# Will this change to a Trainium2 kernel pass its check?

The kernel runs 3 model parts in a row (gemma270, modernb, openelm) on the 8 cores of one Trainium2 chip. It is written with Tile and Bass and kept as a source tree under src/, which a build step joins into one file. The check builds it, runs it in the instruction-level simulator with the race detector on, and compares the outputs with a reference. The source before the change passes.

## The change

~~~diff
--- a/src/common/arena.py
+++ b/src/common/arena.py
@@ -3,10 +3,10 @@
 WIDTH = {F32: 4, BF16: 2}
 P = 128
 MAP = {
-    "const": (0, 5 * 1024),
-    "wire": (5 * 1024, 32 * 1024),
-    "work": (37 * 1024, 47 * 1024),
-    "side": (84 * 1024, 14 * 1024),
+    "const": (0, 4 * 1024),
+    "wire": (4 * 1024, 32 * 1024),
+    "work": (36 * 1024, 44 * 1024),
+    "side": (80 * 1024, 18 * 1024),
     "cache": (98 * 1024, 10 * 1024),
     "ring": (108 * 1024, 99 * 1024 + 512),
 }
--- a/src/common/matrices.py
+++ b/src/common/matrices.py
@@ -4,8 +4,8 @@
 class Matrices:
     def __init__(self, k):
         put = k.arena.shelf["const"].put
-        self.raw = k.arena.shelf["side"].put("c_square", [P, 3 * P], F32)
-        self.block, self.turn, self.swap = (put("c_" + n, [P, P]) for n in ("block", "turn", "swap"))
+        self.raw = k.arena.shelf["side"].put("c_square", [P, 4 * P], F32)
+        self.block, self.turn, self.swap, self.fold = (put("c_" + n, [P, P]) for n in ("block", "turn", "swap", "fold"))
 def load(k):
     with Section(k, "matrices") as s:
         s.load(k.nc.sync.dma_start(k.sq.raw[:], k.nc.inline_tensor(tables.square(), name="t_square")[:, :]))
@@ -13,7 +13,7 @@
 def build(k):
     nc, m = k.nc, k.sq
     with Section(k, "matrices_cast") as s:
-        for i, dst in enumerate((m.block, m.turn, m.swap)):
+        for i, dst in enumerate((m.block, m.turn, m.swap, m.fold)):
             s.pool(nc.gpsimd.tensor_copy(dst[:], m.raw[:, P * i : P * i + P]))
-        s.ends(pool=[m.raw, m.block, m.turn, m.swap])
+        s.ends(pool=[m.raw, m.block, m.turn, m.swap, m.fold])
 
--- a/src/common/tables.py
+++ b/src/common/tables.py
@@ -7,7 +7,8 @@
     low = n[n % 64 < 32]
     turn[low + 32, low] = -1.0
     turn[low, low + 32] = 1.0
-    return np.concatenate([block, turn, np.eye(128)[(n + 64) % 128]], axis=1).astype(np.float32)
+    swap = np.eye(128)[(n + 64) % 128]
+    return np.concatenate([block, turn, swap, swap + np.eye(128)], axis=1).astype(np.float32)
 def gemma_keys():
     c, r, p = np.meshgrid(np.arange(2), np.arange(8), np.arange(16), indexing="ij")
     return (128 * c + 16 * (p // 2) + 2 * r + p % 2).reshape(1, 256).astype(np.float32)
--- a/src/gemma/plan.py
+++ b/src/gemma/plan.py
@@ -27,7 +27,7 @@
         self.y = work("g_y" + s, [P, CH, n], F32)
         self.h = work("g_h" + s, [P, CH, n])
         self.x = work("g_x" + s, [P, CH, n], F32)
-        self.rows = work("g_rows" + s, [n, D])
+        self.rows = shelf.arena.shelf["side"].put("g_rows" + s, [n, D])
         back = shelf.at
         self.qg = work("g_qg" + s, [P, HALVES, HEADS, n])
         self.qsq = work("g_qsq" + s, [P, HALVES, n // 32, HEADS, 32])
--- a/src/modernb/enter.py
+++ b/src/modernb/enter.py
@@ -56,14 +56,15 @@
         for ch in range(5):
             mm = nc.tensor.transpose(flat[:, ch, :], pl.odd[:, ch, :], k.c.ident())
         s.wait(nc.vector, s.pe(mm))
-        s.dve(nc.vector.tensor_copy(pl.hand[:].rearrange("p (d c) -> p d c", c=5), flat.rearrange("p c d -> p d c")))
+        s.wait(nc.vector, s.dve(nc.vector.tensor_copy(pl.hand[:, :640].rearrange("p (d c) -> p d c", c=5), flat.rearrange("p c d -> p d c"))))
+        s.dve(nc.vector.tensor_copy(pl.hand[:, 640:], pl.hand[:, :128]))
         s.ends(pe=[pl.odd, k.c.eye, bank], dve=[pl.hand, bank])
 def receive(k):
     pl, pattern, sizes = k.m, "R (S a) f -> S (a R) f", {"a": ROWS_EACH}
     k.x.scatter(
         "hand",
-        (pl.own[:, :640], pl.hand[8:72, :], pattern, sizes),
-        (pl.halo[:64, :640], pl.hand[0:64, :], pattern, sizes),
-        (pl.halo[64:, :640], pl.hand[16:80, :], pattern, sizes),
+        (pl.own[:], pl.hand[8:72, :], pattern, sizes),
+        (pl.halo[:64, :], pl.hand[0:64, :], pattern, sizes),
+        (pl.halo[64:, :], pl.hand[16:80, :], pattern, sizes),
     )
 
--- a/src/modernb/norm.py
+++ b/src/modernb/norm.py
@@ -8,7 +8,6 @@
     nc, pl, c = k.nc, k.m, k.c
     x, stat, flat, h, bank = pl.own if n == OWN else pl.halo, pl.stat[n], pl.flat[n], pl.h[n], k.arena.bank[NORM[n]]
     with Section(k, f"m_norm{n}") as s:
-        s.wait(nc.vector, s.dve(nc.vector.tensor_copy(x[:, 640:], x[:, :128])))
         for i in range(2):
             last = s.dve(nc.vector.bn_stats(stat[:, 6 * i : 6 * i + 6], x[:, 384 * i : 384 * i + 384]))
         s.wait(nc.vector, last)
--- a/src/modernb/plan.py
+++ b/src/modernb/plan.py
@@ -7,7 +7,7 @@
         k.arena.shelf["work"].reopen()
         work, side, const, wire = (k.arena.shelf[n].put for n in ("work", "side", "const", "wire"))
         self.odd = side("m_odd", [P, 5, 80])
-        self.hand = side("m_hand", [80, 640])
+        self.hand = side("m_hand", [80, D])
         self.own, self.halo = wire("m_own", [OWN, D]), wire("m_halo", [HALO, D])
         self.turns = {OWN: side("m_turns_own", [OWN, 2, P]), HALO: side("m_turns_halo", [HALO, 2, P])}
         self.cos, self.sin = side("m_cos", [P, ALL]), side("m_sin", [P, ALL])
--- a/src/openelm/attn.py
+++ b/src/openelm/attn.py
@@ -11,11 +11,12 @@
     bp, bt, bm = (k.arena.bank[i] for i in (SCORE, TOP, SPREAD))
     with Section(k, "e_soft") as s:
         ps, turned, spread = wide(bp, [PAIRS, KT, 4])[:N], half(bt, [N])[:COLS], wide(bm, [COLS])[:N]
-        nc.tensor.matmul(wide(bp, [KT * COLS])[:N], pl.tail[:, :N], pl.tail[:, 128:], start=True, stop=False)
+        every = wide(bp, [PAIRS, KT, 4])
+        nc.tensor.matmul(wide(bp, [KT * COLS]), pl.tail[:, :128], pl.tail[:, 128:], start=True, stop=False)
         for i in range(PAIRS):
             q2 = pl.q2[:, i // KV, i % KV].rearrange("p u h -> p (u h)")
             for t in range(KT // 2):
-                mm = nc.tensor.matmul(ps[:, i, 2 * t : 2 * t + 2, :], pl.keys[:, i, t, :], q2, start=False, stop=i == PAIRS - 1 and t == KT // 2 - 1)
+                mm = nc.tensor.matmul(every[:, i, 2 * t : 2 * t + 2, :], pl.keys[:, i, t, :], q2, start=False, stop=i == PAIRS - 1 and t == KT // 2 - 1)
         s.wait(nc.vector, s.pe(mm))
         s.wait(nc.tensor, s.dve(nc.vector.tensor_reduce(pl.top[:].rearrange("p (i h) -> p i h", h=4), ps.rearrange("p i t h -> p i h t"), AX.X, ALU.max)))
         s.wait(nc.vector, s.pe(nc.tensor.transpose(turned, pl.top[:], c.ident(N))))
@@ -28,25 +29,31 @@
         s.act(nc.scalar.activation(pl.p[:], pl.soft[:], ACT.Exp))
         s.ends(pe=[pl.tail, pl.keys, pl.q2, pl.top, pl.diag, c.eye, c.ones, bp, bt, bm], dve=[pl.top, pl.m, pl.diag, pl.low, pl.soft, c.eye, bp, bt, bm], act=[pl.soft, pl.p])
 def mix(k, w):
-    nc, pl, c = k.nc, k.e, k.c
+    nc, pl, c, fold = k.nc, k.e, k.c, k.sq.fold
     bt, bm, bb = (k.arena.bank[i] for i in (TOTAL, MIX, BOTH))
     with Section(k, "e_mix") as s:
-        total, pm, both = wide(bt, [PAIRS, 4])[:64], wide(bm, [OWN, KV, 4])[:64], wide(bb, [KV, 2, OWN])
+        total, pm, both = wide(bt, [PAIRS, 4]), wide(bm, [OWN, KV, 2, 4]), wide(bb, [KV, 2, OWN])
         for t in range(KT):
-            mm = nc.tensor.matmul(total, c.ones[:N, :64], pl.p[:, :, t, :], start=t == 0, stop=t == KT - 1)
+            mm = nc.tensor.matmul(total, c.ones[:N, :], pl.p[:, :, t, :], start=t == 0, stop=t == KT - 1)
         s.wait(nc.vector, s.pe(mm))
         inverted = s.dve(nc.vector.reciprocal(pl.inv[:], total.rearrange("p i h -> p (i h)")))
         for i in range(PAIRS):
-            for t in range(KT):
-                n = ROWS + (t == KT - 1)
-                mm = nc.tensor.matmul(pm[:, i // KV, i % KV, :], w.vals[:n, i, 64 * t : 64 * t + 64], pl.p[:n, i, t, :], start=t == 0, stop=t == KT - 1)
+            for t in range(KT // 2):
+                n = ROWS + (t == KT // 2 - 1)
+                p = pl.p[:n, i, 2 * t : 2 * t + 2, :].rearrange("p u h -> p (u h)")
+                out = pm[:, i // KV, i % KV].rearrange("p u h -> p (u h)")
+                mm = nc.tensor.matmul(out, w.vals[:n, i, 128 * t : 128 * t + 128], p, start=t == 0, stop=t == KT // 2 - 1)
         s.wait(nc.vector, inverted, s.pe(mm))
-        s.wait(nc.tensor, s.dve(nc.vector.tensor_tensor(pl.head[:], pm, pl.inv[:].rearrange("p (b k h) -> p b k h", b=OWN, k=KV), ALU.mult)))
-        for odd, matrix in ((0, c.eye[:64, :]), (1, k.sq.swap[:64, :])):
+        inv = pl.inv[:].rearrange("p (b k h) -> p b k h", b=OWN, k=KV)
+        for u, part in enumerate((slice(0, 64), slice(64, 128))):
+            normed = s.dve(nc.vector.tensor_tensor(pl.head[part], pm[part, :, :, u, :], inv[part], ALU.mult))
+        s.wait(nc.tensor, normed)
+        for odd in range(2):
+            part = slice(64 * odd, 64 * odd + 64)
             for kv in range(KV):
                 src = pl.head[:, :, kv, odd::2].rearrange("p b t -> p t b")
-                mm = nc.tensor.matmul(both[:, kv], matrix, src, start=odd == 0 and kv == 0, stop=odd == 1 and kv == KV - 1)
+                mm = nc.tensor.matmul(both[part, kv], fold[:, part], src, start=True, stop=True)
         s.wait(nc.vector, s.pe(mm))
         s.dve(nc.vector.tensor_copy(pl.mix[:].rearrange("p (k t) b -> p k t b", k=KV), both))
-        s.ends(pe=[c.ones, c.eye, k.sq.swap, pl.p, w.vals, pl.head, bt, bm, bb], dve=[pl.inv, pl.head, pl.mix, bt, bm, bb])
+        s.ends(pe=[c.ones, fold, pl.p, w.vals, pl.head, bt, bm, bb], dve=[pl.inv, pl.head, pl.mix, bt, bm, bb])
 
--- a/src/openelm/cache.py
+++ b/src/openelm/cache.py
@@ -23,8 +23,9 @@
         nc.gpsimd.tensor_copy(pl.pick[:], pl.raw[:, 480 : 480 + OWN])
         nc.gpsimd.tensor_copy(pl.tail[:], pl.raw[:1, :416])
         nc.gpsimd.memset(pl.q2[:], 0.0)
+        nc.gpsimd.memset(pl.hid[:], 0.0)
         s.pool(nc.gpsimd.memset(pl.keys[:, :, :, ROWS:], 0.0))
-        s.ends(pool=[pl.raw, pl.pick, pl.tail, pl.q2, pl.keys])
+        s.ends(pool=[pl.raw, pl.pick, pl.tail, pl.q2, pl.hid, pl.keys])
 def angles(k, bank):
     nc, pl, bank = k.nc, k.e, k.arena.bank[bank]
     with Section(k, "e_angles") as s:
--- a/src/openelm/config.py
+++ b/src/openelm/config.py
@@ -5,7 +5,7 @@
 ROWS, KT = 120, 8
 PAIRS = OWN * KV
 COLS = PAIRS * 4
-HT, HP = 4, 112
+HIDDEN, HT = 448, 4
 SENT = CH * OWN // 2 + CH * OWN
 EPS = 1e-6
 CACHE = (6, 7)
--- a/src/openelm/mlp.py
+++ b/src/openelm/mlp.py
@@ -1,8 +1,8 @@
 from concourse import mybir
-from src.common.arena import BF16, half, wide
+from src.common.arena import BF16, P, half, wide
 from src.common.gains import columns
 from src.common.order import Section
-from src.openelm.config import ALL, CH, DOWN, EACH, FINAL, GATE, HP, HT, OWN, SUM
+from src.openelm.config import ALL, CH, DOWN, EACH, FINAL, GATE, HIDDEN, HT, OWN, SUM
 ACT = mybir.ActivationFunctionType
 ALU = mybir.AluOpType
 def gate(k, w):
@@ -10,16 +10,20 @@
     banks = [k.arena.bank[i] for i in GATE]
     with Section(k, "e_gate") as s:
         nc.scalar.preload_act_table_set("silu_and_others")
-        pg, pu = (wide(b, [HT, ALL])[:HP] for b in banks)
+        pg, pu = (wide(b, [HT, ALL]) for b in banks)
         h = pl.every[:, :, : CH * OWN // 2].bitcast(BF16)
         for dst, wt in ((pg, w.gate), (pu, w.up)):
             for i in range(HT):
+                at = min(P * i, HIDDEN - P)
                 for ch in range(CH):
-                    mm = nc.tensor.matmul(dst[:, i, :], wt[:, ch, i::HT], h[:, :, OWN * ch : OWN * ch + OWN], start=ch == 0, stop=ch == CH - 1)
+                    mm = nc.tensor.matmul(dst[:, i, :], wt[:, ch, at : at + P], h[:, :, OWN * ch : OWN * ch + OWN], start=ch == 0, stop=ch == CH - 1)
             if wt is w.gate:
                 s.wait(nc.scalar, s.pe(mm))
         s.wait(nc.vector, s.pe(mm), s.act(nc.scalar.activation(pl.gate[:], pg, ACT.Silu)))
-        s.dve(nc.vector.tensor_tensor(pl.hid[:], pl.gate[:], pu, ALU.mult))
+        full = HIDDEN // P
+        nc.vector.tensor_tensor(pl.hid[:, :full, :], pl.gate[:, :full, :], pu[:, :full, :], ALU.mult)
+        new = slice(P - HIDDEN % P, P)
+        s.dve(nc.vector.tensor_tensor(pl.hid[new, full, :], pl.gate[new, full, :], pu[new, full, :], ALU.mult))
         s.ends(pe=[w.gate, w.up, pl.every, *banks], act=[pl.gate, banks[0]], dve=[pl.gate, pl.hid, banks[1]])
 def down(k, w):
     nc, pl, bank = k.nc, k.e, k.arena.bank[DOWN]
@@ -27,10 +31,11 @@
         y = wide(bank, [CH, ALL])
         for m in range(CH):
             for i in range(HT):
-                mm = nc.tensor.matmul(y[:, m, :], w.down[:, i, columns(m, EACH)], pl.hid[:, i, :], start=i == 0, stop=i == HT - 1)
+                wt = (w.down[:, i] if i < HT - 1 else w.down2[:, 0])[:, columns(m, EACH)]
+                mm = nc.tensor.matmul(y[:, m, :], wt, pl.hid[:, i, :], start=i == 0, stop=i == HT - 1)
         s.wait(nc.vector, s.pe(mm))
         s.dve(nc.vector.tensor_copy(pl.part[:].rearrange("p (c b) -> p c b", b=ALL), y))
-        s.ends(pe=[w.down, pl.hid, bank], dve=[pl.part, bank])
+        s.ends(pe=[w.down, w.down2, pl.hid, bank], dve=[pl.part, bank])
 def total(k):
     nc, pl, c = k.nc, k.e, k.c
     bs, *banks = (k.arena.bank[i] for i in (SUM, *FINAL))
--- a/src/openelm/plan.py
+++ b/src/openelm/plan.py
@@ -1,7 +1,7 @@
 from src.common.arena import F32, P
 from src.common.gains import Gains
-from src.common.stream import blocks, grouped, groups, packed
-from src.openelm.config import ALL, CH, COLS, D, EACH, HP, HT, KT, KV, NT, OWN, PAIRS, QT, ROWS, SENT
+from src.common.stream import blocks, grouped, groups
+from src.openelm.config import ALL, CH, COLS, D, EACH, HIDDEN, HT, KT, KV, NT, OWN, PAIRS, QT, ROWS, SENT
 class Plan:
     def __init__(self, k):
         wire, work, side, const = (k.arena.shelf[n].put for n in ("wire", "work", "side", "const"))
@@ -15,7 +15,7 @@
         self.qnorm = Gains(k, "e_qnorm", ["openelm_g_qn"], P, 1, 0.0, 8.0 * 0.125, "cache")
         self.knorm = Gains(k, "e_knorm", ["openelm_g_kn"], P, 1, 0.0, 8.0, "cache")
         k.arena.shelf["cache"].reopen()
-        self.keys = k.arena.shelf["cache"].put("e_keys", [P, PAIRS, KT // 2, ROWS + 1])
+        self.keys = k.arena.shelf["cache"].put("e_keys", [P, PAIRS, KT // 2, P])
         self.q2 = side("e_q2", [P, OWN, KV, 2, 4])
         self.last = wire("e_last", [ALL, 768])
         k.arena.shelf["work"].reopen()
@@ -26,20 +26,21 @@
         self.h = work("e_h", [P, CH, OWN])
         self.qk, self.qksq, self.q = (work("e_" + n, [P, NT, OWN]) for n in ("qk", "qksq", "q"))
         self.rqk, self.qt, self.qu = (work("e_" + n, [P, NT, OWN], F32) for n in ("rqk", "qt", "qu"))
-        self.v = work("e_v", [OWN, KV * 64])
+        self.v = work("e_v", [OWN, KV, 2, 64])
         self.top = work("e_top", [ROWS + 1, COLS])
         self.m = work("e_m", [COLS, 1], F32)
         self.diag = work("e_diag", [COLS, COLS])
         self.low = work("e_low", [ROWS + 1, COLS], F32)
         self.soft = work("e_soft", [ROWS + 1, PAIRS, KT, 4], F32)
         self.p = work("e_p", [ROWS + 1, PAIRS, KT, 4])
-        self.inv = work("e_inv", [64, COLS], F32)
-        self.head = work("e_head", [64, OWN, KV, 4])
+        self.inv = work("e_inv", [P, COLS], F32)
+        self.head = work("e_head", [P, OWN, KV, 4])
         self.mix = work("e_mix", [P, QT, OWN])
         self.x1 = work("e_x1", [P, CH, OWN], F32)
         self.send = work("e_send", [P, SENT], F32)
         self.every = wire("e_every", [P, 8, SENT], F32)
-        self.gate, self.hid = (work("e_" + n, [HP, HT, ALL]) for n in ("gate", "hid"))
+        self.gate = work("e_gate", [P, HT, ALL])
+        self.hid = side("e_hid", [P, HT, ALL])
         self.part = work("e_part", [P, CH * ALL])
         self.parts = wire("e_parts", [P, 8, CH * ALL])
         self.y = work("e_y", [P, CH, ALL])
@@ -55,6 +56,8 @@
             return plan("e_w" + n, [P, CH, width], groups(ins["openelm_w_" + n][:, :], EACH), view=grouped(EACH))
         self.q, self.k, self.v = rows("q", 768), rows("k", 192), rows("v", 192)
         self.o = plan("e_wo", [P, QT, D], blocks(ins["openelm_w_o"][:, :]))
-        self.gate, self.up = rows("gate", HT * HP), rows("up", HT * HP)
-        self.down = plan("e_wdown", [HP, HT, D], packed(ins["openelm_w_down"][:, :], HP))
+        self.gate, self.up = rows("gate", HIDDEN), rows("up", HIDDEN)
+        down = ins["openelm_w_down"]
+        self.down = plan("e_wdown", [P, HT - 1, D], blocks(down[: P * (HT - 1), :]))
+        self.down2 = plan("e_wdown2", [P, 1, D], blocks(down[HIDDEN - P :, :]))
 
--- a/src/openelm/qkv.py
+++ b/src/openelm/qkv.py
@@ -33,11 +33,12 @@
         for ch in range(CH):
             mm = nc.tensor.matmul(pv, pl.h[:, ch, :], w.v[:, ch, :], start=ch == 0, stop=ch == CH - 1)
         s.wait(nc.scalar, s.pe(mm))
-        valued = s.act(nc.scalar.activation(pl.v[:], pv, ACT.Copy))
-        new = w.vals[ROWS : ROWS + 1].rearrange("p (b k) (t d) -> p b k t d", k=KV, d=64)[:, :, :, KT - 1, :]
+        twice = pv.rearrange("p (k d) -> p k d", k=KV).unsqueeze(2).broadcast_to([OWN, KV, 2, 64])
+        valued = s.act(nc.scalar.activation(pl.v[:], twice, ACT.Copy))
+        new = w.vals[ROWS : ROWS + 1].rearrange("p (b k) e -> p b k e", k=KV)[:, :, :, 64 * KT - 128 :]
         s.wait(nc.sync, valued)
         for b in range(OWN):
-            s.load(nc.sync.dma_start(new[:, b], pl.v[b : b + 1, :].rearrange("p (k d) -> p k d", d=64)))
+            s.load(nc.sync.dma_start(new[:, b], pl.v[b : b + 1].rearrange("p k u d -> p k (u d)")))
         for i in range(NT):
             wt, at = (w.q, 128 * i) if i < QT else (w.k, 64 * (i - QT))
             for ch in range(CH):
--- a/src/schedule.py
+++ b/src/schedule.py
@@ -50,18 +50,16 @@
     cache.small(k)
     consts.build(k)
     nc.scalar.preload_act_table_set("natural_log_exp_and_others")
-    load.enter(k, pl.tok[A])
-    gains.turn(k, pl.norm, bank[6])
-    norm.pre(k, "g0", pl.tok[A], (ENTER[A][2], 0), pl.norm[0])
-    load.angles(k, pl.tok[A])
-    gains.turn(k, pl.knorm, bank[6])
-    gains.turn(k, pl.qnorm, bank[7])
+    for g in GROUPS:
+        load.enter(k, pl.tok[g])
+    gains.turn(k, pl.norm, bank[2])
+    for g in GROUPS:
+        norm.pre(k, "g0", pl.tok[g], (ENTER[g][2], 0), pl.norm[0])
+    for g in GROUPS:
+        load.angles(k, pl.tok[g])
+    gains.turn(k, pl.knorm, bank[0])
+    gains.turn(k, pl.qnorm, bank[5])
     load.mask(k)
-def enter_b(k):
-    pl = k.g
-    load.enter(k, pl.tok[B])
-    norm.pre(k, "g0", pl.tok[B], (ENTER[B][2], 0), pl.norm[0])
-    load.angles(k, pl.tok[B])
 def constants(k):
     bank = k.arena.bank
     matrices.build(k)
@@ -75,8 +73,6 @@
     nc, pl, w = k.nc, k.g, k.gw[l]
     a, b = (pl.tok[g] for g in GROUPS)
     for t in (a, b):
-        if l == 0 and t is b:
-            enter_b(k)
         kv.project(k, l, t, w)
         k.x.gather(
             f"g{l}{t.g.name}",
@@ -143,6 +139,9 @@
     enter.pick(k, b, 40, 32)
     enter.hand(k, 4)
     enter.receive(k)
+    for tokens, bank in ((a, 5), (b, 6)):
+        rows.turn(k, tokens, bank)
+        k.x.gather("y0" + tokens.g.name, (k.g.y0[:, tokens.g.first : tokens.g.first + tokens.n, :], tokens.rows[:], "R p f -> S R p f", {}))
     k.stream.send(behind=[k.m.own, k.m.halo])
     m_norm.center(k, HALO)
     m_norm.center(k, OWN)
@@ -152,15 +151,6 @@
     m_qkv.values(k, w)
     k.stream.free(w.k, w.q, w.v)
     k.stream.send()
-    landing = k.g.y0
-    for t, bank in ((a, 5), (b, 6)):
-        g = t.g
-        rows.turn(k, t, bank)
-        k.x.gather("y0" + g.name, (landing[:, g.first : g.first + g.n, :], t.rows[:], "R p f -> S R p f", {}))
-        first, end = g.first // 2, (g.first + g.n) // 2
-        for r in range(8):
-            dst = k.outs[0][:, :].rearrange("(i r q) d -> r i q d", r=8, q=2)[r, first:end]
-            nc.sync.dma_start(dst, landing[r, g.first : g.first + g.n, :].rearrange("(i q) d -> i q d", q=2))
     m_attn.score(k)
     m_attn.turn(k)
     m_attn.mix(k)
@@ -170,9 +160,16 @@
     m_mlp.gate(k, w)
     k.stream.free(w.gate, w.up)
     k.stream.send()
+    store_y0(k)
     m_mlp.down(k, w)
     k.stream.free(w.down)
     k.stream.send()
+def store_y0(k):
+    for g in GROUPS:
+        first, end = g.first // 2, (g.first + g.n) // 2
+        for r in range(8):
+            dst = k.outs[0][:, :].rearrange("(i r q) d -> r i q d", r=8, q=2)[r, first:end]
+            k.nc.sync.dma_start(dst, k.g.y0[r, g.first : g.first + g.n, :].rearrange("(i q) d -> i q d", q=2))
 def openelm(k):
     nc, pl, w = k.nc, k.e, k.ew
     k.x.scatter("last", (pl.last[:], k.m.rows[40:, :], "R (S b) f -> S (b R) f", {"b": 3}))
~~~

## Review

The change moves shelf borders, tiles between shelves, and reorders enter_b, y0 gather and stores. How does arena.py place tiles in a shelf, what does reopen do, and does it check overlap or overflow?

~~~text
$ cat -n src/common/arena.py | sed -n '1,59p'
1	from concourse import mybir
2	F32, BF16 = mybir.dt.float32, mybir.dt.bfloat16
3	WIDTH = {F32: 4, BF16: 2}
4	P = 128
5	MAP = {
6	    "const": (0, 5 * 1024),
7	    "wire": (5 * 1024, 32 * 1024),
8	    "work": (37 * 1024, 47 * 1024),
9	    "side": (84 * 1024, 14 * 1024),
10	    "cache": (98 * 1024, 10 * 1024),
11	    "ring": (108 * 1024, 99 * 1024 + 512),
12	}
13	PSUM = (2, 2, 1, 1, 1, 1)
14	class Shelf:
15	    def __init__(self, arena, name):
16	        self.arena, self.name = arena, name
17	        first, size = MAP[name]
18	        self.first, self.at, self.end = arena.base + first, arena.base + first, arena.base + first + size
19	    def reopen(self):
20	        self.at = self.first
21	    def put(self, name, shape, dtype=BF16):
22	        size = WIDTH[dtype]
23	        for n in shape[1:]:
24	            size *= n
25	        here = self.at
26	        self.at = here + (size + 31) // 32 * 32
27	        assert self.at <= self.end, f"shelf {self.name} is full at {name}: {self.at - self.end} bytes over"
28	        return self.arena.at(name, shape, dtype, here)
29	class Arena:
30	    def __init__(self, nc):
31	        self.nc = nc
32	        total = max(first + size for first, size in MAP.values())
33	        self.base = (nc.sbuf_base + 63) // 64 * 64
34	        nc.alloc_sbuf_tensor("slab", [P, self.base - nc.sbuf_base + total], mybir.dt.uint8)
35	        self.shelf = {name: Shelf(self, name) for name in MAP}
36	        self.bank = []
37	        for size in PSUM:
38	            tensor = nc.alloc_psum_tensor(f"psum{len(self.bank)}", [P, 512 * size], F32)
39	            self.bank += [Bank(tensor, i) for i in range(size)]
40	    def at(self, name, shape, dtype, offset):
41	        return self.nc.alloc_sbuf_tensor_at(name, list(shape), dtype, offset=offset)
42	class Bank:
43	    def __init__(self, psum, i):
44	        self.psum, self.first = psum, 512 * i
45	    def __getitem__(self, _):
46	        return self.psum[:]
47	def wide(bank, dims, at=0):
48	    return cut(bank.psum[:, bank.first + at :], dims)
49	def half(bank, dims):
50	    return cut(bank.psum[:, bank.first : bank.first + 512].bitcast(BF16), dims)
51	def cut(ap, dims):
52	    size = 1
53	    for n in dims:
54	        size *= n
55	    ap = ap[:, :size]
56	    if len(dims) == 1:
57	        return ap
58	    names = "abcde"[: len(dims)]
59	    return ap.rearrange(f"p ({' '.join(names)}) -> p {' '.join(names)}", **dict(zip(names, dims)))
~~~

Shelf asserts only its own end. Open hazard: shelf overlap of g_rows and e_hid on side. Which tiles does src/gemma/plan.py place on side, work and wire?

~~~text
$ cat -n src/gemma/plan.py | sed -n '1,69p'
1	from src.common.arena import BF16, F32, P
2	from src.common.gains import Gains
3	from src.common.stream import grouped, groups, packed
4	from src.gemma.config import CH, D, EACH, GROUPS, HALVES, HEADS, HT
5	class Tokens:
6	    def __init__(self, k, g):
7	        self.g, self.n = g, g.n
8	    def early(self, work):
9	        n, s = self.n, "_" + self.g.name
10	        self.turns = work("g_turns" + s, [n, 2, P])
11	        self.cos = work("g_cos" + s, [P, n])
12	        self.sin = work("g_sin" + s, [P, 2, n])
13	        self.kg = work("g_kg" + s, [P, HALVES, n])
14	        self.ksq = work("g_ksq" + s, [P, HALVES, n])
15	        self.kt = work("g_kt" + s, [P, HALVES, n], F32)
16	        self.ku = work("g_ku" + s, [P, HALVES, n], F32)
17	        self.rk = work("g_rk" + s, [P, n], F32)
18	        self.ks = work("g_ks" + s, [P, HALVES, n])
19	        self.vs = work("g_vs" + s, [n, 256])
20	        self.q = work("g_q" + s, [P, HALVES, n // 32, HEADS, 32])
21	        self.rq = work("g_rq" + s, [P, n // 32], F32)
22	        self.mix = work("g_mix" + s, [P, HALVES, HEADS, n])
23	    def late(self, shelf):
24	        work, n, s = shelf.put, self.n, "_" + self.g.name
25	        self.sq = work("g_sq" + s, [P, CH, n])
26	        self.rs = work("g_rs" + s, [P, n], F32)
27	        self.y = work("g_y" + s, [P, CH, n], F32)
28	        self.h = work("g_h" + s, [P, CH, n])
29	        self.x = work("g_x" + s, [P, CH, n], F32)
30	        self.rows = work("g_rows" + s, [n, D])
31	        back = shelf.at
32	        self.qg = work("g_qg" + s, [P, HALVES, HEADS, n])
33	        self.qsq = work("g_qsq" + s, [P, HALVES, n // 32, HEADS, 32])
34	        self.qt = work("g_qt" + s, [P, HALVES, HEADS, n])
35	        self.qu = work("g_qu" + s, [P, HALVES, HEADS, n])
36	        end, shelf.at = shelf.at, back
37	        self.gel = [work(f"g_gel{i}" + s, [P, HT // self.g.turns, n]) for i in range(2)]
38	        self.hid = work("g_hid" + s, [P, HT, n])
39	        assert shelf.at <= end
40	        shelf.at = end
41	class Plan:
42	    def __init__(self, k):
43	        work, wire, const = (k.arena.shelf[n].put for n in ("work", "wire", "const"))
44	        self.tok = {g: Tokens(k, g) for g in GROUPS}
45	        self.p = [work(f"g_p{i}", [P, 1280]) for i in range(2)]
46	        self.pt = [work(f"g_pt{i}", [P, 10, P]) for i in range(2)]
47	        self.diag = [work(f"g_diag{i}", [P, P]) for i in range(2)]
48	        self.stat = [work(f"g_stat{i}", [P, 16], F32) for i in range(2)]
49	        for t in self.tok.values():
50	            t.early(work)
51	        for t in self.tok.values():
52	            t.late(k.arena.shelf["work"])
53	        self.keys = [{g: wire(f"g_keys{l}_{g.name}", [P, 8, HALVES, g.n]) for g in GROUPS} for l in range(2)]
54	        self.vals = [{g: wire(f"g_vals{l}_{g.name}", [P, g.n // 16, 256]) for g in GROUPS} for l in range(2)]
55	        self.y0 = k.nc.dram_tensor("y0_all", [8, 160, D], BF16)
56	        self.causal = const("g_causal", [P, 256])
57	        self.places = k.arena.shelf["side"].put("g_places", [P, 257], F32)
58	        self.norm = Gains(k, "g_norm", ["gemma270_g_" + n for n in ("a", "a2", "m", "m2")], D, CH, 1.0, D**0.5)
59	        self.qnorm = Gains(k, "g_qnorm", ["gemma270_g_qn"], 256, 1, 0.0, 16.0 * 0.0625)
60	        self.knorm = Gains(k, "g_knorm", ["gemma270_g_kn"], 256, 1, 0.0, 16.0)
61	class Weights:
62	    def __init__(self, k, layer):
63	        def plan(name, rows, cols, each=None):
64	            src = k.ins["gemma270_w_" + name][layer, :, :]
65	            shape = [P, rows // P, cols]
66	            return k.stream.plan(f"g{layer}_{name}", shape, groups(src, each), view=grouped(each)) if each else k.stream.plan(f"g{layer}_{name}", shape, packed(src))
67	        self.k, self.v, self.q = plan("k", D, 256), plan("v", D, 256), plan("q", D, 1024)
68	        self.o = plan("o", 1024, D, HALVES)
69	        self.gate, self.up, self.down = plan("gate", D, 2048), plan("up", D, 2048), plan("down", 2048, D, EACH)
~~~

The lines place g_rows in work and g_places in side, with wire holding g_keys and g_vals; with the change g_rows joins side. Which modernb tiles lie on work, side, const and wire, and does src/modernb/plan.py reopen side?

~~~text
$ cat -n src/modernb/plan.py | sed -n '1,48p'
1	from src.common.arena import BF16, F32, P
2	from src.common.gains import Gains
3	from src.common.stream import blocks, grouped, groups, packed
4	from src.modernb.config import ALL, CH, D, EACH, HALO, HT, OWN, PAIRS
5	class Plan:
6	    def __init__(self, k):
7	        k.arena.shelf["work"].reopen()
8	        work, side, const, wire = (k.arena.shelf[n].put for n in ("work", "side", "const", "wire"))
9	        self.odd = side("m_odd", [P, 5, 80])
10	        self.hand = side("m_hand", [80, 640])
11	        self.own, self.halo = wire("m_own", [OWN, D]), wire("m_halo", [HALO, D])
12	        self.turns = {OWN: side("m_turns_own", [OWN, 2, P]), HALO: side("m_turns_halo", [HALO, 2, P])}
13	        self.cos, self.sin = side("m_cos", [P, ALL]), side("m_sin", [P, ALL])
14	        self.q = side("m_q", [P, PAIRS, P])
15	        self.band = const("m_band", [P, ALL])
16	        self.places = side("m_places", [P, 2 * ALL + 1], F32)
17	        self.norm = Gains(k, "m_norm", ["modernb_g_a"], D, CH, 0.0, 1.0, "cache")
18	        self.norm2 = Gains(k, "m_norm2", ["modernb_g_m"], D, CH, 0.0, D**0.5, "cache")
19	        self.stat = {OWN: work("m_stat_own", [OWN, 16], F32), HALO: work("m_stat_halo", [HALO, 16], F32)}
20	        self.flat = {OWN: work("m_flat_own", [OWN, D]), HALO: work("m_flat_halo", [HALO, D])}
21	        self.x = work("m_x", [P, CH, OWN], F32)
22	        self.h = {OWN: work("m_h_own", [P, CH, OWN]), HALO: work("m_h_halo", [P, CH, HALO])}
23	        self.kb, self.kt, self.ku = (work("m_" + n, [P, PAIRS, ALL]) for n in ("kb", "kt", "ku"))
24	        self.k = work("m_k", [P, PAIRS, ALL])
25	        self.qb, self.qt, self.qu = (work("m_" + n, [P, PAIRS, OWN]) for n in ("qb", "qt", "qu"))
26	        self.v = {OWN: work("m_v_own", [OWN, D]), HALO: work("m_v_halo", [HALO, D])}
27	        self.p = work("m_p", [P, PAIRS, ALL])
28	        self.pt = {OWN: work("m_pt_own", [OWN, PAIRS, P]), HALO: work("m_pt_halo", [HALO, PAIRS, P])}
29	        self.diag = work("m_diag", [P, PAIRS, P])
30	        self.soft = work("m_soft", [P, 4, PAIRS], F32)
31	        self.mix = work("m_mix", [P, PAIRS, OWN])
32	        self.xb = work("m_xb", [P, CH, OWN])
33	        self.c, self.sq = work("m_c", [P, CH, OWN], F32), work("m_sq", [P, CH, OWN])
34	        self.mean, self.rs = work("m_mean", [P, OWN], F32), work("m_rs", [P, OWN], F32)
35	        self.h2 = work("m_h2", [P, CH, OWN])
36	        self.gel = [work(f"m_gel{i}", [P, 3, OWN]) for i in range(2)]
37	        self.hid = work("m_hid", [P, HT, OWN])
38	        self.y = work("m_y", [P, CH, OWN])
39	        self.rows = work("m_rows", [OWN, D])
40	        self.y1 = k.nc.dram_tensor("y1_all", [8, OWN, D], BF16)
41	class Weights:
42	    def __init__(self, k):
43	        def plan(name, rows, cols, split=packed):
44	            return k.stream.plan("m_w" + name, [P, rows // P, cols], split(k.ins["modernb_w_" + name][:, :]))
45	        self.k, self.q, self.v = (plan(n, D, D) for n in "kqv")
46	        self.o = plan("o", D, D, blocks)
47	        self.gate, self.up = plan("gate", D, 1152), plan("up", D, 1152)
48	        self.down = k.stream.plan("m_wdown", [P, HT, D], groups(k.ins["modernb_w_down"][:, :], EACH), view=grouped(EACH))
~~~

Side is not reopened at modernb: m_odd, m_hand, m_turns, m_cos, m_sin, m_q and m_places follow g_places, while work is reopened at line 7. Where do openelm's tiles lie on side, wire, cache and work?

~~~text
$ cat -n src/openelm/plan.py | sed -n '1,59p'
1	from src.common.arena import F32, P
2	from src.common.gains import Gains
3	from src.common.stream import blocks, grouped, groups, packed
4	from src.openelm.config import ALL, CH, COLS, D, EACH, HP, HT, KT, KV, NT, OWN, PAIRS, QT, ROWS, SENT
5	class Plan:
6	    def __init__(self, k):
7	        wire, work, side, const = (k.arena.shelf[n].put for n in ("wire", "work", "side", "const"))
8	        self.raw = side("e_raw", [ALL, 512], F32)
9	        self.pick = const("e_pick", [ALL, OWN])
10	        self.tail = const("e_tail", [1, P + KT * COLS])
11	        self.angles = side("e_angles", [2, 4, 32])
12	        self.turn = const("e_turn", [P, 2], F32)
13	        self.norm = Gains(k, "e_norm", ["openelm_g_a"], D, EACH, 0.0, D**0.5, "cache")
14	        self.norm2 = Gains(k, "e_norm2", ["openelm_g_m"], D, EACH, 0.0, D**0.5, "cache")
15	        self.qnorm = Gains(k, "e_qnorm", ["openelm_g_qn"], P, 1, 0.0, 8.0 * 0.125, "cache")
16	        self.knorm = Gains(k, "e_knorm", ["openelm_g_kn"], P, 1, 0.0, 8.0, "cache")
17	        k.arena.shelf["cache"].reopen()
18	        self.keys = k.arena.shelf["cache"].put("e_keys", [P, PAIRS, KT // 2, ROWS + 1])
19	        self.q2 = side("e_q2", [P, OWN, KV, 2, 4])
20	        self.last = wire("e_last", [ALL, 768])
21	        k.arena.shelf["work"].reopen()
22	        self.x = work("e_x", [P, CH, OWN], F32)
23	        self.sq = work("e_sq", [P, CH, OWN])
24	        self.rs = work("e_rs", [P, OWN], F32)
25	        self.xr = work("e_xr", [P, CH, OWN], F32)
26	        self.h = work("e_h", [P, CH, OWN])
27	        self.qk, self.qksq, self.q = (work("e_" + n, [P, NT, OWN]) for n in ("qk", "qksq", "q"))
28	        self.rqk, self.qt, self.qu = (work("e_" + n, [P, NT, OWN], F32) for n in ("rqk", "qt", "qu"))
29	        self.v = work("e_v", [OWN, KV * 64])
30	        self.top = work("e_top", [ROWS + 1, COLS])
31	        self.m = work("e_m", [COLS, 1], F32)
32	        self.diag = work("e_diag", [COLS, COLS])
33	        self.low = work("e_low", [ROWS + 1, COLS], F32)
34	        self.soft = work("e_soft", [ROWS + 1, PAIRS, KT, 4], F32)
35	        self.p = work("e_p", [ROWS + 1, PAIRS, KT, 4])
36	        self.inv = work("e_inv", [64, COLS], F32)
37	        self.head = work("e_head", [64, OWN, KV, 4])
38	        self.mix = work("e_mix", [P, QT, OWN])
39	        self.x1 = work("e_x1", [P, CH, OWN], F32)
40	        self.send = work("e_send", [P, SENT], F32)
41	        self.every = wire("e_every", [P, 8, SENT], F32)
42	        self.gate, self.hid = (work("e_" + n, [HP, HT, ALL]) for n in ("gate", "hid"))
43	        self.part = work("e_part", [P, CH * ALL])
44	        self.parts = wire("e_parts", [P, 8, CH * ALL])
45	        self.y = work("e_y", [P, CH, ALL])
46	        self.rows = work("e_rows", [ALL, D])
47	def past(k, name):
48	    src = k.ins["openelm_" + name][:, :, :, :].rearrange("b k (p t) d -> p (b k) (t d)", p=ROWS)
49	    return k.stream.plan("e_" + name, [P, PAIRS, KT * 64], src, rows=ROWS)
50	class Weights:
51	    def __init__(self, k):
52	        ins, plan = k.ins, k.stream.plan
53	        self.vals = past(k, "v_past")
54	        def rows(n, width):
55	            return plan("e_w" + n, [P, CH, width], groups(ins["openelm_w_" + n][:, :], EACH), view=grouped(EACH))
56	        self.q, self.k, self.v = rows("q", 768), rows("k", 192), rows("v", 192)
57	        self.o = plan("e_wo", [P, QT, D], blocks(ins["openelm_w_o"][:, :]))
58	        self.gate, self.up = rows("gate", HT * HP), rows("up", HT * HP)
59	        self.down = plan("e_wdown", [HP, HT, D], packed(ins["openelm_w_down"][:, :], HP))
~~~

The lines show e_hid in work next to e_gate and e_keys reopened over the cache gains; side is not reopened in the plans read. Does src/common/stream.py handle the split e_wdown and e_wdown2, and on which queue do sends wait?

~~~text
$ cat -n src/common/stream.py | sed -n '1,60p'
1	from src.common.arena import BF16
2	RING, PIECE, WINDOW = 32, 5 * 1024, 3
3	class Load:
4	    def __init__(self, tensor, dst, src, span):
5	        self.tensor, self.dst, self.src, self.span = tensor, dst, src, span
6	    def pieces(self):
7	        count = self.dst.shape[1]
8	        step = max(1, PIECE * count // (self.span.stop - self.span.start))
9	        return [slice(i, min(i + step, count)) for i in range(0, count, step)]
10	class Stream:
11	    def __init__(self, k):
12	        self.k, self.shelf, self.loads, self.sent, self.piece, self.live = k, k.arena.shelf["ring"], [], 0, 0, {}
13	        self.sems = [k.tc.alloc_semaphore(f"stream{i}") for i in range(RING)]
14	    def plan(self, name, shape, src, rows=None, view=None):
15	        size = 2
16	        for n in shape[1:]:
17	            size *= n
18	        if self.shelf.at + size > self.shelf.end:
19	            self.shelf.reopen()
20	        first = self.shelf.at
21	        tensor = self.shelf.put(name, shape, BF16)
22	        self.loads.append(Load(tensor, view(tensor[:]) if view else tensor[:rows], src, range(first, self.shelf.at)))
23	        return tensor
24	    def ready(self, most):
25	        out = []
26	        for load in self.loads[self.sent : self.sent + (most or len(self.loads))]:
27	            if any(load.span.start < other.stop and other.start < load.span.stop for other in self.live.values()):
28	                break
29	            self.live[load.tensor.name] = load.span
30	            out.append(load)
31	        return out
32	    def send(self, most=None, behind=()):
33	        nc, loads, table, under_way = self.k.nc, self.ready(most), {}, []
34	        if not loads:
35	            return
36	        with self.k.tc.tile_critical(name=f"stream{self.sent}", done=table):
37	            if behind:
38	                nc.sync.keepalive_nop([nc.sync.lower_ap(t[:]) for t in behind])
39	            for load in loads:
40	                for piece in load.pieces():
41	                    if len(under_way) >= WINDOW:
42	                        nc.sync.wait_ge(*under_way[-WINDOW])
43	                    sem = self.sems[self.piece % RING]
44	                    under_way.append((sem, 16 * sum(sem is other for other, _ in under_way) + 16))
45	                    nc.sync.dma_start(load.dst[:, piece], load.src[:, piece]).then_inc(sem, 16)
46	                    table[under_way[-1]] = [load.tensor[:]]
47	                    self.piece += 1
48	                self.sent += 1
49	            table[under_way[-1]].extend(t[:] for t in behind)
50	    def free(self, *tensors):
51	        for tensor in tensors:
52	            del self.live[tensor.name]
53	def packed(matrix, rows=128):
54	    return matrix.rearrange("(p c) n -> p c n", p=rows)
55	def blocks(matrix, rows=128):
56	    return matrix.rearrange("(c p) n -> p c n", p=rows)
57	def groups(matrix, each, rows=128):
58	    return matrix.rearrange("(c p e) n -> p c e n", p=rows, e=each)
59	def grouped(each):
60	    return lambda t: t.rearrange("p (c e) n -> p c e n", e=each)
~~~

Sends run on nc.sync in list order and ready stops at the first load whose span meets a live one; e_wdown2 is a new last load, so ring placement decides whether it is ever sent. Which sizes D, CH, EACH, OWN and KV does src/openelm/config.py give for the ring sums?

~~~text
$ cat -n src/openelm/config.py | sed -n '1,16p'
1	D, CH, EACH = 1536, 12, 4
2	OWN, ALL = 3, 24
3	QT, KV = 6, 3
4	NT = QT + 2
5	ROWS, KT = 120, 8
6	PAIRS = OWN * KV
7	COLS = PAIRS * 4
8	HT, HP = 4, 112
9	SENT = CH * OWN // 2 + CH * OWN
10	EPS = 1e-6
11	CACHE = (6, 7)
12	ENTER = (0, 1)
13	QKV, VALS, SUMS, TURNED, SWAPPED = 2, 3, 4, 5, 6
14	SCORE, TOP, SPREAD, TOTAL, MIX, BOTH = 0, 1, 2, 3, 4, 5
15	OUT, NORM = 7, 6
16	GATE, DOWN, SUM, FINAL = (0, 1), 2, 3, (4, 5)
~~~

Several sizes are still unnamed for gemma and modernb. Which numeric constants stand in the two remaining config.py files?

~~~text
$ grep -rnE '^[A-Z][A-Za-z_, ]* = |put\(|Gains\(|Group\(' src
src/modernb/norm.py:6:ALU = mybir.AluOpType
src/modernb/config.py:1:D, CH = 768, 6
src/modernb/config.py:2:PAIRS, RUNS = 6, 3
src/modernb/config.py:3:HT, EACH = 9, 3
src/modernb/config.py:4:EPS = 1e-5
src/modernb/config.py:5:OWN, HALO = 64, 128
src/modernb/config.py:6:ALL = OWN + HALO
src/modernb/config.py:7:ROWS_EACH = 8
src/modernb/config.py:8:NORM = {HALO: 4, OWN: 5}
src/modernb/config.py:9:RESIDUAL = 6
src/modernb/config.py:10:KEYS, TURNED = (0, 1, 2), (3, 4, 5)
src/modernb/config.py:11:QUERY = (6, 7)
src/modernb/config.py:12:VALS = {HALO: (0, 1), OWN: (4, 5)}
src/modernb/config.py:13:SCORE, TURN = (2, 3, 6), (0, 1, 4)
src/modernb/config.py:14:MIX, OUT, MEAN, SUMS = 7, 5, 6, 4
src/modernb/config.py:15:GATE = (0, 1, 2, 3)
src/modernb/config.py:16:DOWN, ROWS = 7, 5
src/modernb/mlp.py:5:ACT = mybir.ActivationFunctionType
src/modernb/mlp.py:6:ALU = mybir.AluOpType
src/modernb/attn.py:5:ACT = mybir.ActivationFunctionType
src/modernb/attn.py:6:ALU = mybir.AluOpType
src/modernb/attn.py:7:AX = mybir.AxisListType
src/modernb/plan.py:17:        self.norm = Gains(k, "m_norm", ["modernb_g_a"], D, CH, 0.0, 1.0, "cache")
src/modernb/plan.py:18:        self.norm2 = Gains(k, "m_norm2", ["modernb_g_m"], D, CH, 0.0, D**0.5, "cache")
src/modernb/enter.py:6:ALU = mybir.AluOpType
src/modernb/qkv.py:5:ACT = mybir.ActivationFunctionType
src/modernb/qkv.py:6:ALU = mybir.AluOpType
src/modernb/out.py:6:ALU = mybir.AluOpType
src/gemma/proj.py:5:ACT = mybir.ActivationFunctionType
src/gemma/norm.py:6:ALU = mybir.AluOpType
src/gemma/query.py:6:ACT = mybir.ActivationFunctionType
src/gemma/query.py:7:ALU = mybir.AluOpType
src/gemma/config.py:1:D, CH = 640, 5
src/gemma/config.py:2:HEADS, HALVES = 4, 2
src/gemma/config.py:3:HT = 16
src/gemma/config.py:4:EPS = 1e-6
src/gemma/config.py:11:A, B = Group("a", 0, 64, 2), Group("b", 64, 96, 4)
src/gemma/config.py:12:GROUPS = (A, B)
src/gemma/config.py:13:OWNER = [g for g in GROUPS for _ in g.keys]
src/gemma/config.py:14:EACH = 4
(121 lines in all)
~~~

Terms from the plans place all ring loads as before: e_wdown 39936 to 49152 and e_wdown2 to 52224, with no wrap; side needs at least 15552 of 18432 bytes before any raw gains, and gemma work 44672 of 45056. Open: const within 4096. What do the Gains of src/common/gains.py place, where?

~~~text
$ cat -n src/common/gains.py | sed -n '1,35p'
1	from concourse import mybir
2	from src.common.arena import F32, P, half
3	from src.common.order import Section
4	ALU = mybir.AluOpType
5	class Gains:
6	    def __init__(self, k, name, names, width, each, add, times, shelf="side"):
7	        self.names, self.each, self.add, self.times = names, each, add, times
8	        self.chunks = width // P
9	        self.rows = sum(k.ins[n].shape[0] if len(k.ins[n].shape) == 2 else 1 for n in names)
10	        self.raw = k.arena.shelf[shelf].put(f"{name}_raw", [self.rows, width])
11	        self.cols = k.arena.shelf["const"].put(f"{name}_cols", [P, self.chunks, self.rows], F32)
12	    def __getitem__(self, row):
13	        return self.cols[:, :, row]
14	def columns(c, each):
15	    first = P * each * (c // each)
16	    return slice(first + c % each, first + P * each, each)
17	def load(k, s, g, queue):
18	    at = 0
19	    for n in g.names:
20	        src = k.ins[n]
21	        rows = src.shape[0] if len(src.shape) == 2 else 1
22	        src = src[:, :] if len(src.shape) == 2 else src[:].unsqueeze(0)
23	        point = s.load(queue.dma_start(g.raw[at : at + rows, :], src))
24	        at += rows
25	    return point
26	def turn(k, g, bank):
27	    nc = k.nc
28	    with Section(k, "gains") as s:
29	        flat = half(bank, [g.chunks, (g.rows + 1) // 2 * 2])[:, :, : g.rows]
30	        for c in range(g.chunks):
31	            mm = nc.tensor.transpose(flat[:, c, :], g.raw[:, columns(c, g.each)], k.c.ident(g.rows))
32	        turned = s.pe(mm)
33	        s.wait(nc.vector, turned)
34	        s.dve(nc.vector.tensor_scalar(g.cols[:], flat, g.add, g.times, ALU.add, ALU.mult))
35	        s.ends(pe=[g.raw, k.c.eye, bank], dve=[g.cols, bank])
~~~

The question on const also needs the Consts tiles. Which tiles does src/common/consts.py put on which shelf, and what is the shape of ones?

~~~text
$ cat -n src/common/consts.py | sed -n '1,26p'
1	from concourse import mybir
2	from src.common.arena import F32, P
3	from src.common.order import Section
4	ALU = mybir.AluOpType
5	EPSILONS = [1e-5, 640 * 1e-6, 256 * 1e-6, 768 * 1e-5, 768 * 1e-6, 1536 * 1e-6, 64 * 1e-6]
6	class Consts:
7	    def __init__(self, k):
8	        put = k.arena.shelf["const"].put
9	        self.eye = put("c_eye", [P, P])
10	        self.ones = put("c_ones", [P, P])
11	        self.epsilon = put("c_eps", [P, len(EPSILONS)], F32)
12	    def ident(self, n=P):
13	        return self.eye[:n, :n]
14	    def eps(self, width, eps):
15	        at = EPSILONS.index(width * eps)
16	        return self.epsilon[:, at : at + 1]
17	def build(k):
18	    nc, c = k.nc, k.c
19	    with Section(k, "consts") as s:
20	        ones = s.pool(nc.gpsimd.memset(c.ones[:], 1.0))
21	        s.wait(nc.gpsimd, ones)
22	        nc.gpsimd.affine_select(c.eye[:], c.ones[:], [[-1, P]], ALU.is_equal, 0.0, base=0, channel_multiplier=1)
23	        for i, eps in enumerate(EPSILONS):
24	            last = nc.gpsimd.memset(c.epsilon[:, i : i + 1], eps)
25	        s.pool(last)
26	        s.ends(pool=[c.ones, c.eye, c.epsilon])
~~~

Gains place raw on side or cache and cols on const; by the printed shapes const sums to 3840 of 4096 and side to 17856 of 18432. Also open are the memset of e_hid, the read of e_keys columns past ROWS and the score tail of 128 columns. What do the sections of src/openelm/cache.py write to e_keys, e_tail and e_q2?

~~~text
$ cat -n src/openelm/cache.py | sed -n '1,43p'
1	from src.common import gains, tables
2	from src.common.arena import half
3	from src.common.order import Section
4	from src.openelm.config import ALL, CACHE, KT, OWN, PAIRS, ROWS
5	def small(k):
6	    nc, pl = k.nc, k.e
7	    pick, tail = (nc.inline_tensor(t, name=n) for t, n in ((tables.openelm_pick(), "t_pick"), (tables.openelm_tail(), "t_tail")))
8	    with Section(k, "e_small") as s:
9	        s.load(nc.sync.dma_start(pl.raw[:, 480 : 480 + OWN], pick[:, :]))
10	        s.load(nc.sync.dma_start(pl.raw[:1, :416], tail[:, :]))
11	        for i, name in enumerate(("openelm_cos", "openelm_sin")):
12	            for j in range(4):
13	                s.load(nc.sync.dma_start(pl.angles[i : i + 1, j, :], k.ins[name][:, :]))
14	        for g in (pl.norm, pl.norm2):
15	            gains.load(k, s, g, nc.sync)
16	        for g in (pl.qnorm, pl.knorm):
17	            for i in range(2):
18	                s.load(nc.sync.dma_start(g.raw[:, 64 * i : 64 * i + 64], k.ins[g.names[0]][:].unsqueeze(0)))
19	        s.ends(load=[pl.raw, pl.angles, *(g.raw for g in (pl.norm, pl.norm2, pl.qnorm, pl.knorm))])
20	def constants(k):
21	    nc, pl = k.nc, k.e
22	    with Section(k, "e_constants") as s:
23	        nc.gpsimd.tensor_copy(pl.pick[:], pl.raw[:, 480 : 480 + OWN])
24	        nc.gpsimd.tensor_copy(pl.tail[:], pl.raw[:1, :416])
25	        nc.gpsimd.memset(pl.q2[:], 0.0)
26	        s.pool(nc.gpsimd.memset(pl.keys[:, :, :, ROWS:], 0.0))
27	        s.ends(pool=[pl.raw, pl.pick, pl.tail, pl.q2, pl.keys])
28	def angles(k, bank):
29	    nc, pl, bank = k.nc, k.e, k.arena.bank[bank]
30	    with Section(k, "e_angles") as s:
31	        flat = half(bank, [2])
32	        s.wait(nc.vector, s.pe(nc.tensor.transpose(flat, pl.angles[:].rearrange("i a b -> i (a b)"), k.c.ident(2))))
33	        s.dve(nc.vector.tensor_copy(pl.turn[:], flat))
34	        s.ends(pe=[pl.angles, k.c.eye, bank], dve=[pl.turn, bank])
35	def transpose(k, past, i):
36	    nc, pl, bank = k.nc, k.e, k.arena.bank[CACHE[i % 2]]
37	    with Section(k, f"e_cache{i}") as s:
38	        flat = half(bank, [KT // 2, ROWS])
39	        for t in range(KT // 2):
40	            mm = nc.tensor.transpose(flat[:, t, :], past[:ROWS, i, 128 * t : 128 * t + 128], k.c.ident(ROWS))
41	        s.wait(nc.vector, s.pe(mm))
42	        s.dve(nc.vector.tensor_copy(pl.keys[:, i, :, :ROWS], flat))
43	        s.ends(pe=[past, k.c.eye, bank], dve=[pl.keys, bank])
~~~

e_keys stays on the cache gains. Which columns of e_keys and rows of w.vals does src/openelm/qkv.py write for the new token?

~~~text
$ cat -n src/openelm/qkv.py | sed -n '22,84p'
22	        rooted = norms.root(k, s, pl.rs[:], total, c.eps(D, EPS), norms.sums(k, s, total, pl.sq))
23	        s.wait(nc.vector, rooted)
24	        nc.vector.tensor_copy(pl.x[:], px)
25	        s.wait(nc.vector, s.dve(nc.vector.tensor_tensor(pl.xr[:], px, pl.rs[:].unsqueeze(1).broadcast_to(every), ALU.mult)))
26	        s.dve(nc.vector.tensor_tensor(pl.h[:], pl.xr[:], pl.norm[0].unsqueeze(2).broadcast_to(every), ALU.mult))
27	        s.ends(pe=[pl.last, pl.pick, pl.sq, c.ones, bx, bs], act=[bx, bs, pl.sq, pl.rs, c.epsilon], dve=[bx, pl.x, pl.xr, pl.rs, pl.h, pl.norm.cols])
28	def project(k, w):
29	    nc, pl = k.nc, k.e
30	    bq, bv = (k.arena.bank[i] for i in (QKV, VALS))
31	    with Section(k, "e_qkv") as s:
32	        pq, pv = wide(bq, [NT, OWN]), wide(bv, [KV * 64])[:OWN]
33	        for ch in range(CH):
34	            mm = nc.tensor.matmul(pv, pl.h[:, ch, :], w.v[:, ch, :], start=ch == 0, stop=ch == CH - 1)
35	        s.wait(nc.scalar, s.pe(mm))
36	        valued = s.act(nc.scalar.activation(pl.v[:], pv, ACT.Copy))
37	        new = w.vals[ROWS : ROWS + 1].rearrange("p (b k) (t d) -> p b k t d", k=KV, d=64)[:, :, :, KT - 1, :]
38	        s.wait(nc.sync, valued)
39	        for b in range(OWN):
40	            s.load(nc.sync.dma_start(new[:, b], pl.v[b : b + 1, :].rearrange("p (k d) -> p k d", d=64)))
41	        for i in range(NT):
42	            wt, at = (w.q, 128 * i) if i < QT else (w.k, 64 * (i - QT))
43	            for ch in range(CH):
44	                mm = nc.tensor.matmul(pq[:, i, :], wt[:, ch, at : at + 128], pl.h[:, ch, :], start=ch == 0, stop=ch == CH - 1)
45	        s.wait(nc.scalar, s.pe(mm))
46	        s.act(nc.scalar.activation(pl.qksq[:], pq, ACT.Square))
47	        nc.scalar.activation(pl.qk[:, :QT, :], pq[:, :QT, :], ACT.Copy, scale=pl.qnorm.cols[:, 0, :])
48	        s.act(nc.scalar.activation(pl.qk[:, QT:, :], pq[:, QT:, :], ACT.Copy, scale=pl.knorm.cols[:, 0, :]))
49	        s.ends(pe=[w.q, w.k, w.v, pl.h, bq, bv], act=[bq, bv, pl.v, pl.qk, pl.qksq, pl.qnorm.cols, pl.knorm.cols], load=[pl.v, w.vals])
50	def turn(k):
51	    nc, pl, c, m = k.nc, k.e, k.c, k.sq
52	    bs, bt, bw = (k.arena.bank[i] for i in (SUMS, TURNED, SWAPPED))
53	    with Section(k, "e_turn") as s:
54	        total, rot, swapped = (wide(b, [NT, OWN]) for b in (bs, bt, bw))
55	        summed = s.pe(nc.tensor.matmul(total, m.block[:], pl.qksq[:], start=True, stop=True))
56	        rotated = s.pe(nc.tensor.matmul(rot, m.turn[:], pl.qk[:], start=True, stop=True))
57	        rooted = norms.root(k, s, pl.rqk[:], total, c.eps(64, EPS), summed)
58	        cosed = s.dve(nc.vector.tensor_scalar(pl.qt[:], pl.qk[:], pl.turn[:, 0:1], None, ALU.mult))
59	        s.wait(nc.vector, rotated, cosed)
60	        turned = s.dve(nc.vector.scalar_tensor_tensor(pl.qu[:], rot, pl.turn[:, 1:2], pl.qt[:], ALU.mult, ALU.add))
61	        s.wait(nc.vector, turned, rooted)
62	        normed = s.dve(nc.vector.tensor_tensor(pl.q[:], pl.qu[:], pl.rqk[:], ALU.mult))
63	        s.wait(nc.tensor, normed)
64	        flipped = s.pe(nc.tensor.matmul(swapped, m.swap[:], pl.q[:], start=True, stop=True))
65	        new = pl.keys[64:, :, KT // 2 - 1, ROWS].rearrange("p (b k) -> p b k", k=KV)
66	        s.wait(nc.vector, normed)
67	        s.wait(nc.scalar, flipped)
68	        for lo in (0, 64):
69	            for odd in range(2):
70	                src = pl.q if odd == lo // 64 else swapped
71	                src = src[lo : lo + 64, :QT, :].rearrange("p (k t) b -> p b k t", k=KV)
72	                dst = pl.q2[lo : lo + 64, :, :, lo // 64, odd::2]
73	                if odd == lo // 64:
74	                    nc.vector.tensor_copy(dst, src)
75	                else:
76	                    nc.scalar.copy(dst, src)
77	        nc.vector.tensor_copy(new[:, :, 1], pl.q[64:, QT, :])
78	        s.dve(nc.vector.tensor_copy(new[:, :, 2], pl.q[64:, QT + 1, :]))
79	        s.act(nc.scalar.copy(new[:, :, 0], swapped[64:, QT, :]))
80	        s.ends(
81	            pe=[m.block, m.turn, m.swap, pl.qk, pl.qksq, pl.q, bs, bt, bw],
82	            act=[bs, bw, pl.rqk, pl.q2, pl.keys, c.epsilon],
83	            dve=[pl.qk, pl.qt, pl.qu, pl.rqk, pl.q, pl.q2, pl.keys, pl.turn, bt],
84	        )
~~~

Lines 77 to 79 write the new key through the view of line 65: partitions 64 upward, last pair tile, column ROWS alone; columns 121 to 127 keep the memset zeros. Do src/common/tables.py lines mask row ROWS for tile 6, and set tail columns 121 to 127?

~~~text
$ cat -n src/common/tables.py | sed -n '1,32p'
1	import numpy as np
2	FLOOR = -(2.0**100)
3	def square():
4	    n = np.arange(128)
5	    block = (n[:, None] // 64 == n[None, :] // 64) * 1.0
6	    turn = np.zeros((128, 128))
7	    low = n[n % 64 < 32]
8	    turn[low + 32, low] = -1.0
9	    turn[low, low + 32] = 1.0
10	    return np.concatenate([block, turn, np.eye(128)[(n + 64) % 128]], axis=1).astype(np.float32)
11	def gemma_keys():
12	    c, r, p = np.meshgrid(np.arange(2), np.arange(8), np.arange(16), indexing="ij")
13	    return (128 * c + 16 * (p // 2) + 2 * r + p % 2).reshape(1, 256).astype(np.float32)
14	def gemma_rows():
15	    r, h, a = np.meshgrid(np.arange(8), np.arange(4), np.arange(32), indexing="ij")
16	    return (16 * (a // 2) + 2 * r + a % 2).reshape(8, 128).astype(np.float32)
17	def modernb_keys():
18	    own = np.arange(64.0)
19	    return np.concatenate([own - 64, own + 64, own]).reshape(1, 192).astype(np.float32)
20	def modernb_rows():
21	    return np.tile(np.arange(64.0), 2).reshape(128, 1).astype(np.float32)
22	def modernb_ends():
23	    out = np.zeros((8, 192))
24	    out[0, 0:64] = FLOOR
25	    out[7, 64:128] = FLOOR
26	    return out.astype(np.float32)
27	def openelm_pick():
28	    return np.eye(24)[:, 7::8].astype(np.float32)
29	def openelm_tail():
30	    floor = np.zeros((9, 8, 4))
31	    floor[:, :7] = FLOOR
32	    return np.concatenate([np.eye(128)[120], floor.reshape(288)]).reshape(1, 416).astype(np.float32)
~~~

Table lines give floor for tiles 0 to 6 on row 120 and zero tail there from 121. Open: the collective library and norms.py were not read. Does the changed kernel pass the check?

## Verdict

1. The change moves shelf borders, g_rows and e_hid to side, pairs the value tiles, packs the MLP in 128 rows, and reorders the start and the y0 exchange.
2. Memory: Shelf.put asserts each end. By the printed shapes gemma work sums to 44672 of 45056 bytes; const 3840 of 4096 and side 17856 of 18432 likely. Side is not reopened in the plans read.
3. Ring: e_wdown ends at 49152 and e_wdown2 at 52224, without a wrap; the down weights are freed before the send.
4. e_keys columns from ROWS are zeroed, then lines 77 to 79 of qkv.py write column ROWS through the view of line 65. openelm_tail floors tiles 0 to 6 at row 120, so the copy of the new value in tile 6 meets zero weight.
5. The zeroed e_hid rows 0 to 63 of tile 3 cancel the rows that e_wdown2 repeats.
6. The hand padding copy waits for its source and equals the former copy in norm.py.
7. The y0 stores stay behind the gathers.
8. The collective library was not read, so its effect stays open, weighed as small. The heaviest risk is shelf overflow, and the sums fit.

Forecast: passes.

## The check

~~~text
tile_stack_gemma270_modernb_openelm.py: 36 modules, 1679 lines
Relative error of output 0 in the simulator: 5.856e-03
Relative error of output 1 in the simulator: 6.640e-03
Relative error of output 2 in the simulator: 7.022e-03
1 passed
~~~

## What the pass rests on

The check passed with three small relative errors, so the forecast of passes holds. The choice that carries most is e_hid on side: its zeros are written once in cache.constants in gemma layer 0 and read in the last MLP. Does the kernel fail with a bad read when e_hid lies in the reopened work shelf?

The zeros in rows 0 to 63 of the last e_hid tile are set once, in cache.constants, and e_mlp.gate writes just rows 64 to 127 there. On side, which the plans read do not reopen, the zeros survive. On work, by the printed shapes, e_hid takes offsets 4800 to 4992, inside m_h_own at 4736 to 5504, which norm.py writes on 128 partitions later. The matmul of e_mlp.down should then read bytes last written through m_h_own, or another work tile, and the check for such reads should stop the run.

~~~diff
--- a/src/openelm/plan.py
+++ b/src/openelm/plan.py
@@ -40,7 +40,7 @@
         self.send = work("e_send", [P, SENT], F32)
         self.every = wire("e_every", [P, 8, SENT], F32)
         self.gate = work("e_gate", [P, HT, ALL])
-        self.hid = side("e_hid", [P, HT, ALL])
+        self.hid = work("e_hid", [P, HT, ALL])
         self.part = work("e_part", [P, CH * ALL])
         self.parts = wire("e_parts", [P, 8, CH * ALL])
         self.y = work("e_y", [P, CH, ALL])
~~~

bad read: the run likely stops at the matmul of e_mlp.down in src/openelm/mlp.py, reading e_hid where the bytes were last written through m_h_own, reported as potentially conflicting or uninitialized.

~~~text
tile_stack_gemma270_modernb_openelm.py: 36 modules, 1679 lines
E   concourse.bass_interp.WorkerFailure: Worker process crashed during simulation: 1 (exit code 1), 2 (exit code 1), 3 (exit code 1), 4 (exit code 1), 5 (exit code 1), 6 (exit code 1), 7 (exit code 1), 8 (exit code 1)
E   Worker 1 raised RuntimeError: Attempt to read data for sbuf tensor timed_kernel/e_hid_291 (id: 202) accessed memory that's potentially conflicting with
E     - timed_kernel/m_h_own_215 (debug: Some(OpDebugInfo(OpDebugInfoData { op_name: None, tensorizer_id: None, filename: Some("tile_stack_gemma270_modernb_openelm.py"), lineno: Some(44), bass_funcname: Some("common_arena__Arena.at"), kernel_name: Some("test_tile_stack_gemma270_modernb_openelm:timed_kernel"), 
E    [len(self.mem_ids) = 215]
E   caused by RuntimeError: in instruction I-4882: OpDebugInfo(OpDebugInfoData { op_name: None, tensorizer_id: None, filename: Some("tile_stack_gemma270_modernb_openelm.py"), lineno: Some(1273), bass_funcname: Some("openelm_mlp__down"), kernel_name: Some("test_tile_stack_gemma270_modernb_openelm:timed_kernel"), 
E   (The other workers' errors are in this exception's `raised`, and on stderr.)
1 failed
~~~

## Why

In the changed src/openelm/cache.py, constants sets e_hid to zero. In src/openelm/mlp.py, gate then writes rows 64 to 127 of the last of its four tiles, and down reads all 128 rows there. With e_hid on side the check passed. With e_hid alone moved to the reopened work shelf, where by the printed shapes it lies inside m_h_own, the run stopped in openelm_mlp__down: the read of e_hid met memory potentially conflicting with m_h_own. This bears out the placement; the runs do not isolate the shelf borders, the start order, the y0 exchange or the paired values. Here e_hid on work held in the source before the change, where gate wrote the whole tile before down read it, and failed where some rows relied on the early zeros, which held on side.

Read before the verdict: src/common/arena.py:1-59, src/gemma/plan.py:1-69, src/modernb/plan.py:1-48, src/openelm/plan.py:1-59, src/common/stream.py:1-60, src/openelm/config.py:1-16, src/common/gains.py:1-35, src/common/consts.py:1-26, src/openelm/cache.py:1-43, src/openelm/qkv.py:22-84, src/common/tables.py:1-32.
